# Will this change to a Trainium2 kernel pass its check?

The kernel runs 3 model parts in a row (f5, fnetb, gmlpl) on the 8 cores of one Trainium2 chip. It is written with Tile and Bass and kept as a source tree under src/, which a build step joins into one file. The check builds it, runs it in the instruction-level simulator with the race detector on, and compares the outputs with a reference. The source before the change passes.

## The change

~~~diff
--- a/src/f5/attention.py
+++ b/src/f5/attention.py
@@ -67,11 +67,12 @@
             last = nc.tensor.transpose(out[:, i * 128 : (i + 1) * 128], b.mix[:, 3 * half + i, :], self.consts.eye)
         s.wait(nc.vector, s.up("pe", last))
         self.line = s.up("dve", nc.vector.tensor_copy(b.mixT[:, half * HALF : (half + 1) * HALF], out))
-def attend(nc, arena, b, consts, s):
+def attend(nc, arena, b, consts, s, late):
     at = Attention(nc, arena, b, consts, s)
     ahead = iter([(n, i) for n in range(UNITS) for i in range(3)] + [None] * AHEAD)
     for _ in range(AHEAD):
         at.maximum(*next(ahead))
+    late(nc, arena, s, b)
     for n in range(UNITS):
         at.row(n)
         for i in range(3):
@@ -87,5 +88,5 @@
         at.mix(UNITS - 1, i)
     at.turn(1)
     s.keep(b.q0[:, :], b.q1[:, :], b.k0[:, :], b.k1[:, :], b.v[:, :, :, :], b.pT[:, :, :, :], b.mix[:, :, :], b.mixT[:, :], b.negmax16[:, :], b.rsum[:, :, :],
-           consts.all[:, :], *arena.banks(*range(8)), by="pe act dve")
+           consts.all[:, :], *arena.banks(*range(8)), by="pe act dve pool")
 
--- a/src/f5/project.py
+++ b/src/f5/project.py
@@ -39,39 +39,33 @@
         for k in range(KD):
             last = nc.tensor.matmul(out[:, i * 128 : (i + 1) * 128], b.hT[:, k, a * 128 : (a + 1) * 128], b.wv[:, k, :], start=k == 0, stop=k == KD - 1)
     return s.up("pe", last)
-def keep_values(nc, arena, s, b, marks):
-    for g in range(2):
-        dst = b.v[:, 3 * g : 3 * g + 3, :, 0:E]
-        src = arena.bank(6 + g, 384).rearrange("p (i h e) -> p i h e", i=3, h=2)
-        bv = b.bv[:, :].rearrange("p (h e) -> p h e", h=2).unsqueeze(1).broadcast_to([128, 3, 2, E])
-        s.wait(nc.vector, marks[g])
-        last = s.up("dve", nc.vector.tensor_tensor(dst, src, bv, ALU.add))
-    return last
-def raw(nc, arena, s, b, cols, done):
-    return [s.up("act", activate(nc, arena, s, b, cols, part, h, done)) for part in range(2) for h in range(2)]
-def activate(nc, arena, s, b, cols, part, h, done):
+def keep_values(nc, arena, s, b, g, mark=None):
+    dst = b.v[:, 3 * g : 3 * g + 3, :, 0:E]
+    src = arena.bank(6 + g, 384).rearrange("p (i h e) -> p i h e", i=3, h=2)
+    bv = b.bv[:, :].rearrange("p (h e) -> p h e", h=2).unsqueeze(1).broadcast_to([128, 3, 2, E])
+    s.wait(nc.vector, mark)
+    return s.up("dve", nc.vector.tensor_tensor(dst, src, bv, ALU.add))
+def raw(nc, arena, s, b, cols, part, h, done):
     dst, bias = ((b.qraw, "b_q"), (b.kraw, "b_k"))[part]
     s.wait(nc.scalar, done[2 * part + h])
-    return nc.scalar.activation(dst[:, h * HALF : (h + 1) * HALF], arena.bank(2 * part + h, HALF), ACTF.Identity, bias=cols.col(bias), scale=1.0)
-def swap(nc, arena, s, b, consts, made, part, free):
-    src, done = (b.qraw, b.kraw)[part], []
-    for h in range(2):
-        s.wait(nc.tensor, made[2 * part + h], free[h])
-        out = arena.bank((4, 0)[part] + h, HALF)
-        done.append(s.up("pe", nc.tensor.matmul(out, consts.swap, src[:, h * HALF : (h + 1) * HALF], start=True, stop=True)))
-    return done
-def rotate(nc, arena, s, b, swapped, part):
+    ins = nc.scalar.activation(dst[:, h * HALF : (h + 1) * HALF], arena.bank(2 * part + h, HALF), ACTF.Identity, bias=cols.col(bias), scale=1.0)
+    return s.up("act", ins)
+def swap(nc, arena, s, b, consts, part, h, made, free=None):
+    src = (b.qraw, b.kraw)[part]
+    s.wait(nc.tensor, made, free)
+    return s.up("pe", nc.tensor.matmul(arena.bank((4, 2)[part] + h, HALF), consts.swap, src[:, h * HALF : (h + 1) * HALF], start=True, stop=True))
+def sine(nc, arena, s, b, part, h, mark):
+    tmp, at = (b.rot, b.rot2)[part], slice(h * HALF, (h + 1) * HALF)
+    s.wait(nc.vector, mark)
+    return s.up("dve", nc.vector.tensor_tensor(tmp[:, at], arena.bank((4, 2)[part] + h, HALF), b.sinT[:, at], ALU.mult))
+def rotated(nc, s, b, part, at, mark):
     src, tmp = ((b.qraw, b.rot), (b.kraw, b.rot2))[part]
-    for h in range(2):
-        at = slice(h * HALF, (h + 1) * HALF)
-        s.wait(nc.vector, swapped[h])
-        sine = s.up("dve", nc.vector.tensor_tensor(tmp[:, at], arena.bank((4, 0)[part] + h, HALF), b.sinT[:, at], ALU.mult))
-    turned = s.up("dve", nc.vector.tensor_tensor(src[:, :], src[:, :], b.cosT[:, :], ALU.mult))
+    turned = s.up("dve", nc.vector.tensor_tensor(src[:, at], src[:, at], b.cosT[:, at], ALU.mult))
     dsts = ((b.q0, b.q1), (b.k0, b.k1))[part]
     for engine in (nc.vector, nc.gpsimd):
-        s.wait(engine, sine, turned)
-    s.up("dve", nc.vector.tensor_tensor(dsts[0][0:E, :], tmp[0:E, :], src[0:E, :], ALU.add))
-    s.up("pool", nc.gpsimd.tensor_tensor(dsts[1][E:, :], tmp[E:, :], src[E:, :], ALU.add))
+        s.wait(engine, mark, turned)
+    s.up("pool", nc.gpsimd.tensor_tensor(dsts[1][E:, at], tmp[E:, at], src[E:, at], ALU.add))
+    return s.up("dve", nc.vector.tensor_tensor(dsts[0][0:E, at], tmp[0:E, at], src[0:E, at], ALU.add))
 def prepare(nc, s, b):
     fills = ((b.v[:, :, :, E : E + 1], 1.0), (b.q0[E:, :], 0.0), (b.k0[E:, :], 0.0), (b.k0[E : E + 1, :], 1.0),
              (b.q1[0:E, :], 0.0), (b.k1[0:E, :], 0.0), (b.k1[0:1, :], 1.0))
@@ -81,18 +75,24 @@
     prepare(nc, s, b)
     marks = hidden(nc, arena, s, b, stream)
     done = queries_and_keys(nc, arena, s, b, marks)
-    made = raw(nc, arena, s, b, cols, done)
-    first = values(nc, arena, s, b, marks, 0)
-    q = swap(nc, arena, s, b, consts, made, 0, marks[4:6])
-    second = values(nc, arena, s, b, marks, 1)
-    k = swap(nc, arena, s, b, consts, made, 1, made[0:2])
-    s.wait(nc.tensor, made[3])
-    s.up("pe", warm(nc, arena, consts, 2, WARM_ROPE))
-    rotate(nc, arena, s, b, q, 0)
-    rotate(nc, arena, s, b, k, 1)
-    s.wait(nc.tensor, keep_values(nc, arena, s, b, (first, second)))
-    modulate.turn_gates(nc, s, b, consts, arena.bank(6, 128, rows=48))
-    s.keep(b.hT[:, :, :], b.wq[:, :, :], b.wk[:, :, :], b.wv[:, :, :], b.qraw[:, :], b.kraw[:, :], b.rot[:, :], b.rot2[:, :], b.q0[:, :], b.q1[:, :], b.k0[:, :], b.k1[:, :],
-           b.v[:, :, :, :], by="pe act dve pool")
+    k_raw = [raw(nc, arena, s, b, cols, 1, h, done) for h in range(2)]
+    q_raw = [raw(nc, arena, s, b, cols, 0, h, done) for h in range(2)]
+    gates = modulate.turn_gates(nc, s, b, consts, arena.bank(5, 128, rows=48))
+    values(nc, arena, s, b, marks, 0)
+    k = [swap(nc, arena, s, b, consts, 1, h, k_raw[h]) for h in range(2)]
+    q = [swap(nc, arena, s, b, consts, 0, h, q_raw[h], (None, gates)[h]) for h in range(2)]
+    v = values(nc, arena, s, b, marks, 1)
+    warm(nc, arena, consts, 0, WARM_ROPE)
+    sine(nc, arena, s, b, 1, 0, k[0])
+    rotated(nc, s, b, 1, slice(0, T), sine(nc, arena, s, b, 1, 1, k[1]))
+    rotated(nc, s, b, 0, slice(0, HALF), sine(nc, arena, s, b, 0, 0, q[0]))
+    sine(nc, arena, s, b, 0, 1, q[1])
+    keep_values(nc, arena, s, b, 1, v)
+    s.keep(b.hT[:, :, :], b.wq[:, :, :], b.wk[:, :, :], b.wv[:, :, :], b.qraw[:, :], b.kraw[:, :], b.rot[:, :], b.rot2[:, :], b.q0[:, :], b.q1[:, :],
+           b.k0[:, :], b.k1[:, :], b.v[:, :, :, :], by="pe act dve pool")
     s.keep(b.mod[:, :, :], b.cosT[:, :], b.sinT[:, :], b.bv[:, :], cols.cols[:, :], consts.all[:, :], consts.raw[:, :], *arena.banks(*range(8)), by="pe act dve")
+def late(nc, arena, s, b):
+    rotated(nc, s, b, 0, slice(HALF, T), None)
+    keep_values(nc, arena, s, b, 0)
+    s.keep(b.qraw[:, :], b.rot[:, :], b.cosT[:, :], b.bv[:, :], by="dve pool")
 
--- a/src/schedule.py
+++ b/src/schedule.py
@@ -35,9 +35,8 @@
     stream.load([w_mod[0], x[2], w_mod[1]])
     stream.load([(dst[:, :, :], chunks(ins["f5_w_" + n])) for n, dst in (("q", b.wq), ("k", b.wk), ("v", b.wv))])
     stream.load([(b.bv[:, :], ins["f5_b_v"].partition_broadcast(128)), *consts.late(nc)])
-def own_loads(stream, b, f, ins, me):
-    stream.together([(b.x_own[BLOCK * i : BLOCK * (i + 1), :], ins["f5_x"][bass.ds(me * BLOCK + 256 * (2 - i), BLOCK), :]) for i in range(3)])
-    stream.together(loads.token_tables(f, ins, me, 2 * (me // 2) + (me + 1) % 2))
+def own_rows(b, ins, me):
+    return [(b.x_own[BLOCK * i : BLOCK * (i + 1), :], ins["f5_x"][bass.ds(me * BLOCK + 256 * (2 - i), BLOCK), :]) for i in range(3)]
 def blocks_of(out, rows, n):
     return [(out[256 * (n - 1 - k) : 256 * (n - k), :].rearrange("(c i) d -> c i d", i=BLOCK), rows[:, BLOCK * k : BLOCK * (k + 1), :]) for k in range(n)]
 def gmlp_loads(stream, g, own, ins, me):
@@ -88,11 +87,12 @@
             stream.together([(b.rows[0:1, n * D : (n + 1) * D], ins[w].unsqueeze(0)) for n, w in enumerate(("f5_b_o", "f5_b_down"))])
             modulate.gates(nc, b, scratch)
             me = nc.sync.partition_id()
-            own_loads(stream, b, f, ins, me)
+            stream.together(own_rows(b, ins, me))
+            with sections.open("attention", "pe act dve pool") as s:
+                attention.attend(nc, arena, b, consts, s, project.late)
+            stream.together(loads.token_tables(f, ins, me, 2 * (me // 2) + (me + 1) % 2))
             stream.hold()
             stream.load(b.w_down.loads(ins["f5_w_down"]) + weights[0][0:1])
-            with sections.open("attention", "pe act dve") as s:
-                attention.attend(nc, arena, b, consts, s)
             with sections.open("tables", "pe act pool") as s:
                 tables.turn(nc, arena, s, f, consts, 6)
             keep_warm(nc, arena, sections, consts, 4, WARM_MIX)
~~~

## Review

Nothing has been printed yet beyond the change itself. The change reorders the projection, moves the rotation of half of the queries and a value add into the attention section, and moves the loads of the token tables. Which files make up src/, so that the owners of sections, semaphores and memory can be opened?

~~~text
$ wc -l src/*
    1 src/NAME
  206 src/build.py
   33 src/common/arena.py
   20 src/common/columns.py
   46 src/common/consts.py
   42 src/common/exchange.py
   24 src/common/norm.py
   26 src/common/pieces.py
   40 src/common/section.py
   28 src/common/stream.py
   11 src/common/warm.py
   90 src/f5/attention.py
    8 src/f5/config.py
   37 src/f5/ffn.py
   39 src/f5/front.py
   29 src/f5/ln1.py
   35 src/f5/modulate.py
   27 src/f5/norm2.py
   30 src/f5/oproj.py
   31 src/f5/plan.py
   97 src/f5/project.py
   24 src/f5/rope.py
   12 src/f5/tail.py
    6 src/fnetb/config.py
   32 src/fnetb/ffn.py
   17 src/fnetb/layer.py
   11 src/fnetb/loads.py
   33 src/fnetb/mix.py
   28 src/fnetb/norm1.py
   24 src/fnetb/norm2.py
   24 src/fnetb/plan.py
   13 src/fnetb/tables.py
   19 src/fnetb/vectors.py
    6 src/gmlpl/config.py
   51 src/gmlpl/gate.py
   15 src/gmlpl/norm.py
   16 src/gmlpl/plan.py
   49 src/gmlpl/project.py
   22 src/gmlpl/tables.py
   19 src/gmlpl/total.py
   15 src/main.py
  160 src/schedule.py
 1496 total
~~~

The result listed 42 or so source files, 1496 lines together, with the section helper in src/common/section.py and the projection in src/f5/project.py. What does src/f5/project.py look like up to line 78 before the change, and what waits does each step have?

~~~text
$ cat -n src/f5/project.py | sed -n '1,78p'
1	from concourse import mybir
2	from src.f5 import modulate
3	from src.common.warm import warm
4	from src.f5.config import E, KD, KT, T, WARM_ROPE
5	from src.f5.rope import by_position, by_row
6	ALU, ACTF = mybir.AluOpType, mybir.ActivationFunctionType
7	HALF = T // 2
8	BY_ACT = (1, 4, 6)
9	def hidden(nc, arena, s, b, stream):
10	    ready = modulate.one_plus(nc, s, b)
11	    s.wait(nc.vector, ready)
12	    stream.step(nc.vector)
13	    s.wait(nc.scalar, ready)
14	    mod, marks = modulate.flat(b), []
15	    for k in range(KD):
16	        dst, src = by_position(b.hT[:, k, :]), by_row(arena.bank16(k, T))
17	        shift, scale = mod[:, k : k + 1], mod[:, 8 + k : 9 + k]
18	        if k in BY_ACT:
19	            marks.append(s.up("act", nc.scalar.activation(dst, src, ACTF.Identity, bias=shift, scale=scale)))
20	        else:
21	            marks.append(s.up("dve", nc.vector.tensor_scalar(dst, src, scale, shift, ALU.mult, ALU.add)))
22	    return marks
23	def queries_and_keys(nc, arena, s, b, marks):
24	    s.wait(nc.tensor, *marks[0:4])
25	    done = []
26	    for k in range(KD):
27	        s.wait(nc.tensor, marks[k])
28	        for part in range(2):
29	            for h in range(2):
30	                ins = nc.tensor.matmul(arena.bank(2 * part + h, HALF), (b.wq, b.wk)[part][:, k, :], b.hT[:, k, h * HALF : (h + 1) * HALF], start=k == 0, stop=k == KD - 1)
31	                if k == KD - 1:
32	                    done.append(s.up("pe", ins))
33	    return done
34	def values(nc, arena, s, b, marks, g):
35	    out = arena.bank(6 + g, 384)
36	    s.wait(nc.tensor, marks[6 + g])
37	    for i in range(3):
38	        a = 3 * g + i
39	        for k in range(KD):
40	            last = nc.tensor.matmul(out[:, i * 128 : (i + 1) * 128], b.hT[:, k, a * 128 : (a + 1) * 128], b.wv[:, k, :], start=k == 0, stop=k == KD - 1)
41	    return s.up("pe", last)
42	def keep_values(nc, arena, s, b, marks):
43	    for g in range(2):
44	        dst = b.v[:, 3 * g : 3 * g + 3, :, 0:E]
45	        src = arena.bank(6 + g, 384).rearrange("p (i h e) -> p i h e", i=3, h=2)
46	        bv = b.bv[:, :].rearrange("p (h e) -> p h e", h=2).unsqueeze(1).broadcast_to([128, 3, 2, E])
47	        s.wait(nc.vector, marks[g])
48	        last = s.up("dve", nc.vector.tensor_tensor(dst, src, bv, ALU.add))
49	    return last
50	def raw(nc, arena, s, b, cols, done):
51	    return [s.up("act", activate(nc, arena, s, b, cols, part, h, done)) for part in range(2) for h in range(2)]
52	def activate(nc, arena, s, b, cols, part, h, done):
53	    dst, bias = ((b.qraw, "b_q"), (b.kraw, "b_k"))[part]
54	    s.wait(nc.scalar, done[2 * part + h])
55	    return nc.scalar.activation(dst[:, h * HALF : (h + 1) * HALF], arena.bank(2 * part + h, HALF), ACTF.Identity, bias=cols.col(bias), scale=1.0)
56	def swap(nc, arena, s, b, consts, made, part, free):
57	    src, done = (b.qraw, b.kraw)[part], []
58	    for h in range(2):
59	        s.wait(nc.tensor, made[2 * part + h], free[h])
60	        out = arena.bank((4, 0)[part] + h, HALF)
61	        done.append(s.up("pe", nc.tensor.matmul(out, consts.swap, src[:, h * HALF : (h + 1) * HALF], start=True, stop=True)))
62	    return done
63	def rotate(nc, arena, s, b, swapped, part):
64	    src, tmp = ((b.qraw, b.rot), (b.kraw, b.rot2))[part]
65	    for h in range(2):
66	        at = slice(h * HALF, (h + 1) * HALF)
67	        s.wait(nc.vector, swapped[h])
68	        sine = s.up("dve", nc.vector.tensor_tensor(tmp[:, at], arena.bank((4, 0)[part] + h, HALF), b.sinT[:, at], ALU.mult))
69	    turned = s.up("dve", nc.vector.tensor_tensor(src[:, :], src[:, :], b.cosT[:, :], ALU.mult))
70	    dsts = ((b.q0, b.q1), (b.k0, b.k1))[part]
71	    for engine in (nc.vector, nc.gpsimd):
72	        s.wait(engine, sine, turned)
73	    s.up("dve", nc.vector.tensor_tensor(dsts[0][0:E, :], tmp[0:E, :], src[0:E, :], ALU.add))
74	    s.up("pool", nc.gpsimd.tensor_tensor(dsts[1][E:, :], tmp[E:, :], src[E:, :], ALU.add))
75	def prepare(nc, s, b):
76	    fills = ((b.v[:, :, :, E : E + 1], 1.0), (b.q0[E:, :], 0.0), (b.k0[E:, :], 0.0), (b.k0[E : E + 1, :], 1.0),
77	             (b.q1[0:E, :], 0.0), (b.k1[0:E, :], 0.0), (b.k1[0:1, :], 1.0))
78	    for dst, value in fills:
~~~

The lines showed every step up to line 78: swap waits at line 59 on the activations and on a free mark, and hidden reads bank16(k) for each k. The helper behind s.up, s.wait and s.keep has not been printed yet, and every wait in the changed lines passes through it. What does src/common/section.py do with a wait on None, a keep and the closing of a section?

~~~text
$ cat -n src/common/section.py | sed -n '1,40p'
1	from contextlib import contextmanager
2	LINES = ("pe", "act", "dve", "pool", "dma")
3	class Section:
4	    def __init__(self, sems):
5	        self.sems, self.count, self.done, self.kept = sems, dict.fromkeys(sems, 0), {}, []
6	    def up(self, line, ins, *final):
7	        step = 16 if line == "dma" else 1
8	        self.count[line] += step
9	        ins.then_inc(self.sems[line], step)
10	        mark = (self.sems[line], self.count[line])
11	        if final:
12	            self.done.setdefault(mark, []).extend(final)
13	        return mark
14	    def wait(self, engine, *marks):
15	        for mark in marks:
16	            if mark is not None:
17	                engine.wait_ge(*mark)
18	    def keep(self, *tensors, by):
19	        self.kept.append((tensors, by))
20	    def close(self):
21	        for line, n in self.count.items():
22	            if n:
23	                self.done.setdefault((self.sems[line], n), [])
24	        for tensors, by in self.kept:
25	            for line in by.split():
26	                self.done[(self.sems[line], self.count[line])].extend(tensors)
27	class Sections:
28	    def __init__(self, tc):
29	        self.tc, self.turn = tc, dict.fromkeys(LINES, 0)
30	        self.sems = {line: [tc.alloc_semaphore(f"{line}_{i}") for i in range(2)] for line in LINES}
31	    @contextmanager
32	    def open(self, name, lines):
33	        sems = {}
34	        for line in lines.split():
35	            sems[line] = self.sems[line][self.turn[line] % 2]
36	            self.turn[line] += 1
37	        s = Section(sems)
38	        with self.tc.tile_critical(name=name, done=s.done):
39	            yield s
40	            s.close()
~~~

The helper showed that wait skips None, that each line has two semaphores taken in turn, and that kept tensors are tied to the last count of each line named in by. Taking pool in attention shifts that turn for later sections. The late work reads b.qraw, b.rot, b.cosT and b.bv in attention. Where does src/f5/plan.py place these tensors, and what shares their bytes?

~~~text
$ cat -n src/f5/plan.py | sed -n '1,31p'
1	from src.common.arena import BF16, F32, Region
2	from src.common.pieces import Cols, Rows
3	from src.f5.config import D, E, FF, KD, KF, KT, OWN, T
4	class Buffers:
5	    def __init__(self, arena, zones):
6	        def lay(region, **tensors):
7	            for name, (shape, dtype) in tensors.items():
8	                setattr(self, name, arena.place("f5_" + name, region.take(shape, dtype), shape, dtype))
9	        def rest(region):
10	            return Region(region.next, region.end - region.next)
11	        region = Region(*zones["ffn"])
12	        self.w_up = Cols(arena, region, "f5_w_up", [128, KD, FF], 4)
13	        self.w_down = Rows(arena, region, "f5_w_down", [128, KF, D], 4)
14	        self.w_o = Rows(arena, Region(*zones["proj"]), "f5_w_o", [128, KD, D], 2)
15	        front = Region(*zones["front"])
16	        lay(front, wq=([128, KD, 128], BF16), wk=([128, KD, 128], BF16), wv=([128, KD, 128], BF16), hT=([128, KD, T], BF16))
17	        region = rest(front)
18	        self.x = Rows(arena, region, "f5_x", [128, KT, D], 3)
19	        self.w_mod = Rows(arena, region, "f5_w_mod", [128, KD, 768], 2)
20	        lay(rest(front), qraw=([128, T], BF16), kraw=([128, T], BF16), rot=([128, T], BF16), rot2=([128, T], BF16),
21	            q0=([128, T], BF16), q1=([128, T], BF16), k0=([128, T], BF16), k1=([128, T], BF16),
22	            v=([128, KT, 2, E + 1], BF16), pT=([128, 2, KT, T // 2], BF16),
23	            mix=([128, KT, 128], BF16), mixT=([128, T], BF16), mixR=([128, KD, OWN], BF16))
24	        lay(rest(front), hidT=([128, KF, OWN], BF16), y=([OWN, 768], BF16), y_rest=([OWN, 256], BF16))
25	        lay(Region(*zones["front"]), rows=([128, 2 * D], BF16), x1=([OWN, D], F32), xn1=([OWN, D], BF16), h2T=([128, KD, OWN], BF16))
26	        lay(Region(zones["fnet"][0] + 4096, 3072), cos2=([128, KT, 128], BF16), sin2=([128, KT, 128], BF16))
27	        lay(Region(*zones["f5"]), cs=([128, 2, KT, 32], BF16), cosT=([128, T], BF16), sinT=([128, T], BF16), bv=([128, 128], BF16),
28	            x_own=([OWN, D], BF16), gates=([OWN, 2, D], F32),
29	            nbias=([128, KT, 1], F32), mod_own=([128, 6], F32), mod=([128, 8, 6], F32), modT=([48, 128], F32),
30	            silu=([128, 8], F32), silu16=([128, 8], BF16), stats=([128, KT, 2, 6], F32), mv=([128, KT, 2], F32),
31	            rstd=([128, KT, 1], F32), negmax16=([128, 2 * KT], BF16), rsum=([128, 3, 1], F32))
~~~

The plan puts qraw at the start of the rest of front and cosT and bv in the f5 zone, apart from x_own. What does src/f5/modulate.py do in turn_gates and gates, and with which marks and banks?

~~~text
$ cat -n src/f5/modulate.py | sed -n '1,35p'
1	from concourse import mybir
2	from src.f5.config import KD
3	ALU, ACTF = mybir.AluOpType, mybir.ActivationFunctionType
4	def silu_cond(nc, s, b, cols):
5	    cond = cols.col("cond", 0, KD)
6	    s.wait(nc.scalar, cols.ready)
7	    s.wait(nc.vector, s.up("act", nc.scalar.activation(b.silu[:, :], cond, ACTF.Tanh, scale=0.5)))
8	    s.wait(nc.vector, s.up("dve", nc.vector.tensor_scalar(b.silu[:, :], b.silu[:, :], 1.0, 0.5, ALU.add, ALU.mult)))
9	    return s.up("dve", nc.vector.tensor_tensor(b.silu16[:, :], b.silu[:, :], cond, ALU.mult))
10	def product(nc, s, b, out, half):
11	    first = half * KD // 2
12	    for j in range(6):
13	        for k in range(first, first + KD // 2):
14	            last = nc.tensor.matmul(out[:, j : j + 1], b.w_mod[k][:, j * 128 : (j + 1) * 128], b.silu16[:, k : k + 1], start=k == first, stop=k == first + KD // 2 - 1)
15	    return s.up("pe", last)
16	def own(nc, s, b, outs, marks, bias):
17	    s.wait(nc.vector, marks[0])
18	    s.wait(nc.vector, s.up("dve", nc.vector.tensor_tensor(b.mod_own[:, :], outs[0], bias, ALU.add)))
19	    s.wait(nc.vector, marks[1])
20	    return s.up("dve", nc.vector.tensor_tensor(b.mod_own[:, :], outs[1], b.mod_own[:, :], ALU.add), b.mod_own[:, :])
21	def flat(b):
22	    return b.mod[:, :, :].rearrange("p r c -> p (r c)")
23	def one_plus(nc, s, b):
24	    pair = b.mod[:, :, :].rearrange("p r c -> p (r c)").rearrange("p (m k) -> p m k", k=KD)
25	    for m in (1, 4):
26	        last = s.up("dve", nc.vector.tensor_scalar_add(pair[:, m, :], pair[:, m, :], 1.0))
27	    return last
28	def turn_gates(nc, s, b, consts, out):
29	    s.wait(nc.vector, s.up("pe", nc.tensor.transpose(out, flat(b), consts.eye32)))
30	    return s.up("dve", nc.vector.tensor_copy(b.modT[:, :], out), b.modT[:, :])
31	def gates(nc, b, scratch):
32	    nc.sync.dma_start(out=scratch[:, :], in_=b.modT[:, :])
33	    for i, m in enumerate((2, 5)):
34	        row = scratch[8 * m : 8 * m + 8, :].rearrange("k p -> (k p)")
35	        nc.sync.dma_start(out=b.gates[:, i, :], in_=row.partition_broadcast(b.gates.shape[0]))
~~~

turn_gates frees bank 5 by a DVE mark. Attention now runs the late work after its first four maxima. What are the waits, banks and tensors of src/f5/attention.py, above all before the first unit and for the second half of the queries?

~~~text
$ cat -n src/f5/attention.py | sed -n '1,80p'
1	from concourse import mybir
2	from src.f5.config import E, KT, SCALE, T
3	ALU, ACTF, AX = mybir.AluOpType, mybir.ActivationFunctionType, mybir.AxisListType
4	HALF = T // 2
5	UNITS = 4
6	AHEAD = 4
7	class Attention:
8	    def __init__(self, nc, arena, b, consts, s):
9	        self.nc, self.arena, self.b, self.consts, self.s = nc, arena, b, consts, s
10	        self.top, self.spent, self.made, self.eaten = [], [], [], []
11	        self.line = self.mixed = None
12	    def operands(self, n):
13	        b, h = self.b, n % 2
14	        return ((b.q0, b.k0), (b.q1, b.k1))[h] + ((E, 0)[h],)
15	    def maximum(self, n, i):
16	        nc, s, b, (q, k, _) = self.nc, self.s, self.b, self.operands(n)
17	        m, a = len(self.top), 3 * (n // 2) + i
18	        out = self.arena.bank(2 * (m % 2), T)
19	        if m >= 2:
20	            s.wait(nc.tensor, self.top[m - 2])
21	        for at, size in ((0, 512), (512, 256)):
22	            last = nc.tensor.matmul(out[:, at : at + size], q[:, a * 128 : (a + 1) * 128], k[:, at : at + size], start=True, stop=True)
23	        s.wait(nc.vector, s.up("pe", last))
24	        self.top.append(s.up("dve", nc.vector.tensor_reduce(b.negmax16[:, m : m + 1], out, AX.X, ALU.max, negate=True)))
25	    def row(self, n):
26	        nc, s, b, (q, _, row) = self.nc, self.s, self.b, self.operands(n)
27	        line = self.arena.bank(7, HALF)[row : row + 1, :]
28	        s.wait(nc.tensor, self.line)
29	        s.wait(nc.tensor, self.top[3 * n + 2])
30	        for i in range(3):
31	            last = nc.tensor.matmul(line[:, i * 128 : (i + 1) * 128], b.negmax16[:, 3 * n + i : 3 * n + i + 1], self.consts.eye, start=True, stop=True)
32	        s.wait(nc.scalar, s.up("pe", last))
33	        half = n // 2
34	        self.line = s.up("act", nc.scalar.copy(q[row : row + 1, half * HALF : (half + 1) * HALF], line))
35	    def weight(self, n, a):
36	        nc, s, b, (q, k, _) = self.nc, self.s, self.b, self.operands(n)
37	        w, half = len(self.spent), n // 2
38	        out = self.arena.bank(4 + w % 2, HALF)
39	        if a == 0:
40	            s.wait(nc.tensor, self.line)
41	        if w >= 2:
42	            s.wait(nc.tensor, self.spent[w - 2])
43	        s.wait(nc.scalar, s.up("pe", nc.tensor.matmul(out, k[:, a * 128 : (a + 1) * 128], q[:, half * HALF : (half + 1) * HALF], start=True, stop=True)))
44	        if a == 0 and n >= 2:
45	            s.wait(nc.scalar, self.eaten[n - 2])
46	        self.spent.append(s.up("act", nc.scalar.activation(b.pT[:, n % 2, a, :], out, ACTF.Exp, scale=SCALE)))
47	    def mix(self, n, i):
48	        nc, s, b, h, half = self.nc, self.s, self.b, n % 2, n // 2
49	        out = self.arena.bank(6, 3 * (E + 1))
50	        if i == 0:
51	            s.wait(nc.tensor, self.spent[6 * n + 5], self.mixed)
52	        for a in range(KT):
53	            last = nc.tensor.matmul(out[:, i * (E + 1) : (i + 1) * (E + 1)], b.pT[:, n % 2, a, i * 128 : (i + 1) * 128], b.v[:, a, h, :], start=a == 0, stop=a == KT - 1)
54	        if i < 2:
55	            return
56	        self.eaten.append(s.up("pe", last))
57	        o = out.rearrange("p (i e) -> p i e", i=3)
58	        s.wait(nc.vector, self.eaten[n])
59	        s.wait(nc.vector, s.up("dve", nc.vector.reciprocal(b.rsum[:, :, :], o[:, :, E : E + 1])))
60	        dst = b.mix[:, 3 * half : 3 * half + 3, h * E : (h + 1) * E]
61	        self.mixed = s.up("dve", nc.vector.tensor_tensor(dst, o[:, :, 0:E], b.rsum[:, :, :].broadcast_to([128, 3, E]), ALU.mult))
62	    def turn(self, half):
63	        nc, s, b = self.nc, self.s, self.b
64	        out = self.arena.bank16(7, HALF)
65	        s.wait(nc.tensor, self.mixed, self.line)
66	        for i in range(3):
67	            last = nc.tensor.transpose(out[:, i * 128 : (i + 1) * 128], b.mix[:, 3 * half + i, :], self.consts.eye)
68	        s.wait(nc.vector, s.up("pe", last))
69	        self.line = s.up("dve", nc.vector.tensor_copy(b.mixT[:, half * HALF : (half + 1) * HALF], out))
70	def attend(nc, arena, b, consts, s):
71	    at = Attention(nc, arena, b, consts, s)
72	    ahead = iter([(n, i) for n in range(UNITS) for i in range(3)] + [None] * AHEAD)
73	    for _ in range(AHEAD):
74	        at.maximum(*next(ahead))
75	    for n in range(UNITS):
76	        at.row(n)
77	        for i in range(3):
78	            at.weight(n, 2 * i)
79	            at.weight(n, 2 * i + 1)
80	            if n:
~~~

Lines 18 to 46 showed maxima and weights waiting on DVE, ACT and PE marks, with no pool mark read so far. Hazards: the pool write of q1's second half, the unmarked warm, bank 6, the pool parity, the moved loads. What do lines 80 to 90 wait on?

~~~text
$ cat -n src/f5/attention.py | sed -n '70,90p'
70	def attend(nc, arena, b, consts, s):
71	    at = Attention(nc, arena, b, consts, s)
72	    ahead = iter([(n, i) for n in range(UNITS) for i in range(3)] + [None] * AHEAD)
73	    for _ in range(AHEAD):
74	        at.maximum(*next(ahead))
75	    for n in range(UNITS):
76	        at.row(n)
77	        for i in range(3):
78	            at.weight(n, 2 * i)
79	            at.weight(n, 2 * i + 1)
80	            if n:
81	                at.mix(n - 1, i)
82	            maximum = next(ahead)
83	            if maximum:
84	                at.maximum(*maximum)
85	    at.turn(0)
86	    for i in range(3):
87	        at.mix(UNITS - 1, i)
88	    at.turn(1)
89	    s.keep(b.q0[:, :], b.q1[:, :], b.k0[:, :], b.k1[:, :], b.v[:, :, :, :], b.pT[:, :, :, :], b.mix[:, :, :], b.mixT[:, :], b.negmax16[:, :], b.rsum[:, :, :],
90	           consts.all[:, :], *arena.banks(*range(8)), by="pe act dve")
~~~

Lines 12 to 90 showed that the attention steps after the insertion wait on no pool mark, so q1's second half may be read on PE at maximum (3, 0) while Pool still writes it. The entry and exit of a critical section decide whether the late work and the warm matmul are covered at the boundaries. Which pages of docs describe tile_critical and its done marks?

~~~text
$ grep -rnE 'tile_critical|done=' docs
(library or docs, not printed)
~~~

The search pointed to lines 118 to 160 of docs/trainium-docs/programming-models/02-tile.md for critical sections. It showed that Tile adds no waits between the instructions of a section's body and that with done= the ordering is shared by Tile and the kernel. What do those lines say about entry waits and semaphore reuse?

~~~text
$ cat -n docs/trainium-docs/programming-models/02-tile.md | sed -n '116,176p'
(library or docs, not printed)
~~~

Lines 118 to 176 showed that Tile adds no wait between instructions of one body and that, with done=, a body instruction waits for earlier work on its own tensors, while code behind the section waits for the listed counts where it depends on how the body used a listed tensor. So the missing pool wait stays the kernel's own task. Which zones do the tensors of src/fnetb/plan.py lie in?

~~~text
$ grep -rnE 'def |zones|Region|lay\(|=\(\[' src/fnetb/plan.py
1:from src.common.arena import BF16, F32, Region
5:    def __init__(self, arena, zones):
6:        def lay(region, **tensors):
9:        first, second = Region(*zones["fnet"]), Region(*zones["ffn"])
10:        lay(first, cosd=([128, KD, D], BF16), sind=([128, KD, D], BF16))
13:        lay(Region(zones["f5"][0], 4096), ct_rows=([128, 2, SLOTS * 128], BF16), ct_turn=([128, 2, SLOTS, 128], BF16))
14:        lay(Region(*zones["proj"]), rows=([1, 5 * D], BF16), ga=([128, D], BF16), gb=([128, D], BF16), bb=([128, D], BF16))
15:        lay(Region(*zones["act"]), x0=([128, SLOTS, D], BF16), uT=([128, KD, 2 * MINE], BF16), z=([128, D], F32), zn=([128, D], BF16),
16:            xT=([128, KD, MINE], BF16), hT=([128, KF, MINE], BF16), part0=([128, HALF_D], BF16), part1=([128, HALF_D], BF16),
17:            recv0=([128, HALF_D], BF16), recv1=([128, HALF_D], BF16), res=([128, D], F32))
18:        lay(Region(*zones["front"]), spare=([128, 2 * HALF_FF], BF16), x2=([128, D], F32), bab=([128, D], F32), spare2=([128, D], F32),
19:            nx16=([128, D], BF16), xp=([128, D], BF16), x1=([128, SLOTS, D], BF16))
20:        lay(Region(*zones["small"]), stats=([128, 2, 6], F32), mv=([128, 2], F32), rstd=([128, 1], F32), nbias=([128, 1], F32),
21:            stats2=([128, 2, 6], F32), mv2=([128, 2], F32), rstd2=([128, 1], F32))
22:        self.ct = arena.place("fn_ct", zones["ct"][0], [128, SLOTS, 2, MINE], BF16)
~~~

The plan put ct_rows at the start of the f5 zone, where the plan of f5 begins with cs. The moved loads come from token_tables. Which destinations does src/fnetb/loads.py give in token_tables, so that their bytes can be compared with cosT, qraw, rot and bv?

~~~text
$ cat -n src/fnetb/loads.py | sed -n '1,11p'
1	from concourse import bass
2	from src.common.stream import chunks
3	def token_tables(f, ins, pid, sibling):
4	    out = []
5	    for part, name in enumerate(("cos_t", "sin_t")):
6	        for r, (core, block) in enumerate(((pid, 1), (pid, 0), (sibling, 1), (sibling, 0))):
7	            out.append((f.ct_rows[32 * r : 32 * r + 32, part, :], ins["fnetb_" + name][bass.ds(core * 32 + 256 * block, 32), :]))
8	    return out
9	def weights(f, ins, i):
10	    table = [(dst[:, :, :], chunks(ins["fnetb_" + n])) for n, dst in (("cos_d", f.cosd), ("sin_d", f.sind))] if i == 0 else []
11	    return table + f.up[i].loads(ins[f"fnetb_w_m{i}up"]) + f.down[i].loads(ins[f"fnetb_w_m{i}down"])
~~~

The destinations are in ct_rows. The columns that the late add and maximum (3, 0) share depend on T, and the rows that Pool writes on E. Which values does src/f5/config.py give to T and E?

~~~text
$ grep -rnE = src/f5/config.py
1:T, D, FF, HEADS, E = 768, 1024, 2048, 16, 64
2:CORES = 8
3:OWN, BLOCK, BLOCKS = 96, 32, 3
4:KD, KF, KT = D // 128, FF // 128, T // 128
5:EPS = 1e-6
6:SCALE = 0.125
7:PER_CORE = D // CORES
8:WARM_MOD, WARM_ROPE, WARM_MIX, WARM_NORM, WARM_END = 60, 12, 14, 16, 0
~~~

config.py gives T 768, E 64. HALF is 768 // 2 = 384, and maximum (3, 0) has a = 3 * (3 // 2) + 0 = 3, so it reads q1 from column 3 * 128 = 384. Is the unwaited Pool write what the check reports?

## Verdict

1. The change moves the second query half's last rotation and the value add of bank 6 into attention, after four maxima; token tables load afterwards.
2. Before, Pool wrote q1 in project, whose keep listed q1 under pool, so attention's accesses waited. Now rotated writes q1[E:, HALF:T] inside attention, where Tile adds no waits between the body's own instructions.
3. Weightiest risk: PE maximum (3, 0), m = 9, reads q1 from column 384 after waiting for DVE mark top[7] (lines 19 to 22). Late drops the returned DVE mark, the Pool mark goes nowhere, and attention.py lines 1 to 90 wait on no Pool mark. DVE order does not cover Pool, and the keep by pool acts after the body. This should fire.
4. q0 and v: maximum (2, 0) waits for top[4], and row(1) waits for top[5] before mix(0); both reductions follow late on DVE, so these and bank 6 close.
5. Project banks: k swaps wait for k_raw on banks 2 and 3; q swap 1 waits for gates on bank 5; bank 0's warm follows the q_raw[0] wait and precedes maximum (0, 0) on PE. This is closed.
6. ct_rows overlies cosT; the keep in late lists cosT and bv, and at the edges of a body with done= Tile orders accesses to aliases, tensors that alloc_sbuf_tensor_at placed on shared bytes under different names. This is closed.
7. Pool's turn shifts, but with done= the core's own increment of a listed semaphore is held until the count of the previous section on it is complete. The collectives in exchange.py were not read; that part remains open at low weight.

Forecast: data race.

## The check

~~~text
tile_stack_f5_fnetb_gmlpl.py: 40 modules, 1332 lines
E   concourse.bass_interp.WorkerRaceCondition: Worker process crashed during simulation: 1 (exit code 1), 2 (exit code 1), 3 (exit code 1), 4 (exit code 1), 5 (exit code 1), 6 (exit code 1), 7 (exit code 1), 8 (exit code 1)
E   Worker 1 raised bass_rust.RaceCondition: Single-core race (core 0)
E   READ(timed_kernel/f5_q1_131) without proper synchronization with prior op WRITE(timed_kernel/f5_q1_131) which is Pool instruction #26, but this READ is only synchronized with Pool instructions through #24.
E   Prior Instruction I-873 :  PL TensorTensor wait:S[Pool_88]>=1 out=[dt.bfloat16@timed_kernel/f5_q1_131_set+49536:[[768, 64], [1, 384]]] in=[dt.bfloat16@timed_kernel/f5_rot_128_set+49536:[[768, 64], [1, 384]], dt.bfloat16@timed_kernel/f5_qraw_126_set+49536:[[768, 64], [1, 384]]] op=AluOpType.add  update:S[pool_0]++1 layer=timed_kernel
E   Current Instruction I-986 :  PE Matmult wait:S[dve_0]>=49 out=[dt.float32@banks1_set:[[1024, 128], [1, 512]]] in=[dt.bfloat16@timed_kernel/f5_k1_133_set:[[768, 128], [1, 512]], dt.bfloat16@timed_kernel/f5_q1_131_set+384:[[768, 128], [1, 128]]] start_tensor_calc=True stop_tensor_calc=True tile_size=(128, 128) tile_position=(0, 0)  layer=timed_kernel
E   Prior WRITE AP: PhysicalAccessPattern(ap=[[768, 64], [1, 384]], offset=49536, dtype=dt.bfloat16, dynamic_ap_info=None, memref='timed_kernel/f5_q1_131', memsetref='timed_kernel/f5_q1_131_set', shape_register=None, bass_ap=None)
E   Current READ AP: PhysicalAccessPattern(ap=[[768, 128], [1, 128]], offset=384, dtype=dt.bfloat16, dynamic_ap_info=None, memref='timed_kernel/f5_q1_131', memsetref='timed_kernel/f5_q1_131_set', shape_register=None, bass_ap=None)
E   Shadow view of prior WRITE:522
E   Shadow view of current READ:273
E   Prior Instruction Traceback:
E     File "test_sim_stack_f5_fnetb_gmlpl.py", line 1161, in test_tile_stack_f5_fnetb_gmlpl
E       _rtest()
E     File "test_sim_stack_f5_fnetb_gmlpl.py", line 867, in test_tile_stack_f5_fnetb_gmlpl
E       _ret = tile_stack_f5_fnetb_gmlpl_kernel(tc, ins, outs)
E     File "src/main.py:15, in tile_stack_f5_fnetb_gmlpl_kernel
E       schedule__run(tc, ins, outs)
E     File "src/schedule.py:92, in schedule__run
E       f5_attention__attend(nc, arena, b, consts, s, f5_project__late)
E     File "src/f5/attention.py:75, in f5_attention__attend
E       late(nc, arena, s, b)
E     File "src/f5/project.py:95, in f5_project__late
E       f5_project__rotated(nc, s, b, 0, slice(f5_project__HALF, f5_config__T), None)
E     File "src/f5/project.py:67, in f5_project__rotated
E       s.up("pool", nc.gpsimd.tensor_tensor(dsts[1][f5_config__E:, at], tmp[f5_config__E:, at], src[f5_config__E:, at], f5_project__ALU.add))
E   Current Instruction Traceback:
E     File "test_sim_stack_f5_fnetb_gmlpl.py", line 1161, in test_tile_stack_f5_fnetb_gmlpl
E       _rtest()
E     File "test_sim_stack_f5_fnetb_gmlpl.py", line 867, in test_tile_stack_f5_fnetb_gmlpl
E       _ret = tile_stack_f5_fnetb_gmlpl_kernel(tc, ins, outs)
E     File "src/main.py:15, in tile_stack_f5_fnetb_gmlpl_kernel
E       schedule__run(tc, ins, outs)
E     File "src/schedule.py:92, in schedule__run
E       f5_attention__attend(nc, arena, b, consts, s, f5_project__late)
E     File "src/f5/attention.py:85, in f5_attention__attend
E       at.maximum(*maximum)
E     File "src/f5/attention.py:22, in maximum
E       last = nc.tensor.matmul(out[:, at : at + size], q[:, a * 128 : (a + 1) * 128], k[:, at : at + size], start=True, stop=True)
E   caused by RuntimeError: in instruction I-986: OpDebugInfo(OpDebugInfoData { op_name: None, tensorizer_id: None, filename: Some("tile_stack_f5_fnetb_gmlpl.py"), lineno: Some(376), bass_funcname: Some("f5_attention__Attention.maximum"), kernel_name: Some("test_tile_stack_f5_fnetb_gmlpl:timed_kernel"), 
E   (The other workers' errors are in this exception's `raised`, and on stderr.)
1 failed
~~~

## Finding the cause

The output answered yes: the race detector names the Pool add that writes q1 from project.py line 67 and the PE matmul from maximum at attention.py line 22, reached from line 85. What are the exact lines of rotated and late in the changed src/f5/project.py, so that the Pool mark can be passed on?

~~~text
$ cat -n src/f5/project.py | sed -n '55,97p'
55	    s.wait(nc.tensor, made, free)
56	    return s.up("pe", nc.tensor.matmul(arena.bank((4, 2)[part] + h, HALF), consts.swap, src[:, h * HALF : (h + 1) * HALF], start=True, stop=True))
57	def sine(nc, arena, s, b, part, h, mark):
58	    tmp, at = (b.rot, b.rot2)[part], slice(h * HALF, (h + 1) * HALF)
59	    s.wait(nc.vector, mark)
60	    return s.up("dve", nc.vector.tensor_tensor(tmp[:, at], arena.bank((4, 2)[part] + h, HALF), b.sinT[:, at], ALU.mult))
61	def rotated(nc, s, b, part, at, mark):
62	    src, tmp = ((b.qraw, b.rot), (b.kraw, b.rot2))[part]
63	    turned = s.up("dve", nc.vector.tensor_tensor(src[:, at], src[:, at], b.cosT[:, at], ALU.mult))
64	    dsts = ((b.q0, b.q1), (b.k0, b.k1))[part]
65	    for engine in (nc.vector, nc.gpsimd):
66	        s.wait(engine, mark, turned)
67	    s.up("pool", nc.gpsimd.tensor_tensor(dsts[1][E:, at], tmp[E:, at], src[E:, at], ALU.add))
68	    return s.up("dve", nc.vector.tensor_tensor(dsts[0][0:E, at], tmp[0:E, at], src[0:E, at], ALU.add))
69	def prepare(nc, s, b):
70	    fills = ((b.v[:, :, :, E : E + 1], 1.0), (b.q0[E:, :], 0.0), (b.k0[E:, :], 0.0), (b.k0[E : E + 1, :], 1.0),
71	             (b.q1[0:E, :], 0.0), (b.k1[0:E, :], 0.0), (b.k1[0:1, :], 1.0))
72	    for dst, value in fills:
73	        s.wait(nc.gpsimd, s.up("pool", nc.gpsimd.memset(dst, value)))
74	def run(nc, arena, s, b, cols, consts, stream):
75	    prepare(nc, s, b)
76	    marks = hidden(nc, arena, s, b, stream)
77	    done = queries_and_keys(nc, arena, s, b, marks)
78	    k_raw = [raw(nc, arena, s, b, cols, 1, h, done) for h in range(2)]
79	    q_raw = [raw(nc, arena, s, b, cols, 0, h, done) for h in range(2)]
80	    gates = modulate.turn_gates(nc, s, b, consts, arena.bank(5, 128, rows=48))
81	    values(nc, arena, s, b, marks, 0)
82	    k = [swap(nc, arena, s, b, consts, 1, h, k_raw[h]) for h in range(2)]
83	    q = [swap(nc, arena, s, b, consts, 0, h, q_raw[h], (None, gates)[h]) for h in range(2)]
84	    v = values(nc, arena, s, b, marks, 1)
85	    warm(nc, arena, consts, 0, WARM_ROPE)
86	    sine(nc, arena, s, b, 1, 0, k[0])
87	    rotated(nc, s, b, 1, slice(0, T), sine(nc, arena, s, b, 1, 1, k[1]))
88	    rotated(nc, s, b, 0, slice(0, HALF), sine(nc, arena, s, b, 0, 0, q[0]))
89	    sine(nc, arena, s, b, 0, 1, q[1])
90	    keep_values(nc, arena, s, b, 1, v)
91	    s.keep(b.hT[:, :, :], b.wq[:, :, :], b.wk[:, :, :], b.wv[:, :, :], b.qraw[:, :], b.kraw[:, :], b.rot[:, :], b.rot2[:, :], b.q0[:, :], b.q1[:, :],
92	           b.k0[:, :], b.k1[:, :], b.v[:, :, :, :], by="pe act dve pool")
93	    s.keep(b.mod[:, :, :], b.cosT[:, :], b.sinT[:, :], b.bv[:, :], cols.cols[:, :], consts.all[:, :], consts.raw[:, :], *arena.banks(*range(8)), by="pe act dve")
94	def late(nc, arena, s, b):
95	    rotated(nc, s, b, 0, slice(HALF, T), None)
96	    keep_values(nc, arena, s, b, 0)
97	    s.keep(b.qraw[:, :], b.rot[:, :], b.cosT[:, :], b.bv[:, :], by="dve pool")
~~~

The wait belongs on PE ahead of the maxima that read the late columns. What are the exact lines of attend in the changed src/f5/attention.py around the call of late and the later maxima?

~~~text
$ cat -n src/f5/attention.py | sed -n '70,92p'
70	def attend(nc, arena, b, consts, s, late):
71	    at = Attention(nc, arena, b, consts, s)
72	    ahead = iter([(n, i) for n in range(UNITS) for i in range(3)] + [None] * AHEAD)
73	    for _ in range(AHEAD):
74	        at.maximum(*next(ahead))
75	    late(nc, arena, s, b)
76	    for n in range(UNITS):
77	        at.row(n)
78	        for i in range(3):
79	            at.weight(n, 2 * i)
80	            at.weight(n, 2 * i + 1)
81	            if n:
82	                at.mix(n - 1, i)
83	            maximum = next(ahead)
84	            if maximum:
85	                at.maximum(*maximum)
86	    at.turn(0)
87	    for i in range(3):
88	        at.mix(UNITS - 1, i)
89	    at.turn(1)
90	    s.keep(b.q0[:, :], b.q1[:, :], b.k0[:, :], b.k1[:, :], b.v[:, :, :, :], b.pT[:, :, :, :], b.mix[:, :, :], b.mixT[:, :], b.negmax16[:, :], b.rsum[:, :, :],
91	           consts.all[:, :], *arena.banks(*range(8)), by="pe act dve pool")
~~~

The lines showed that rotated hands back the DVE mark of q0 at line 68, that late drops it at line 95, and that attend calls late at line 75 and takes the later maxima at line 85. The patch hands the Pool mark to attend and waits on PE before maximum (3, 0). Does the check then pass?

The message names Pool's add into q1[64:128, 384:768] (project.py line 67, called from late at line 95) and PE's matmul of maximum, which reads q1 from column 384 and waits for dve_0 at 49 alone. Only Pool instructions through #24 were ordered before that read, while the write is #26. The read is maximum (3, 0), since a = 3 * (3 // 2) + 0 = 3 and 3 * 128 = 384. Its wait is a reduction on DVE, and DVE does not wait for Pool's add. Moving the second query half from project, where keep listed q1 under pool, into attention at line 75 removed the order; late returns no mark and attend waits for none.

~~~diff
--- a/src/f5/attention.py
+++ b/src/f5/attention.py
@@ -72,7 +72,7 @@
     ahead = iter([(n, i) for n in range(UNITS) for i in range(3)] + [None] * AHEAD)
     for _ in range(AHEAD):
         at.maximum(*next(ahead))
-    late(nc, arena, s, b)
+    filled = late(nc, arena, s, b)
     for n in range(UNITS):
         at.row(n)
         for i in range(3):
@@ -81,6 +81,8 @@
             if n:
                 at.mix(n - 1, i)
             maximum = next(ahead)
+            if maximum == (UNITS - 1, 0):
+                s.wait(nc.tensor, filled)
             if maximum:
                 at.maximum(*maximum)
     at.turn(0)
--- a/src/f5/project.py
+++ b/src/f5/project.py
@@ -64,8 +64,8 @@
     dsts = ((b.q0, b.q1), (b.k0, b.k1))[part]
     for engine in (nc.vector, nc.gpsimd):
         s.wait(engine, mark, turned)
-    s.up("pool", nc.gpsimd.tensor_tensor(dsts[1][E:, at], tmp[E:, at], src[E:, at], ALU.add))
-    return s.up("dve", nc.vector.tensor_tensor(dsts[0][0:E, at], tmp[0:E, at], src[0:E, at], ALU.add))
+    s.up("dve", nc.vector.tensor_tensor(dsts[0][0:E, at], tmp[0:E, at], src[0:E, at], ALU.add))
+    return s.up("pool", nc.gpsimd.tensor_tensor(dsts[1][E:, at], tmp[E:, at], src[E:, at], ALU.add))
 def prepare(nc, s, b):
     fills = ((b.v[:, :, :, E : E + 1], 1.0), (b.q0[E:, :], 0.0), (b.k0[E:, :], 0.0), (b.k0[E : E + 1, :], 1.0),
              (b.q1[0:E, :], 0.0), (b.k1[0:E, :], 0.0), (b.k1[0:1, :], 1.0))
@@ -92,7 +92,8 @@
            b.k0[:, :], b.k1[:, :], b.v[:, :, :, :], by="pe act dve pool")
     s.keep(b.mod[:, :, :], b.cosT[:, :], b.sinT[:, :], b.bv[:, :], cols.cols[:, :], consts.all[:, :], consts.raw[:, :], *arena.banks(*range(8)), by="pe act dve")
 def late(nc, arena, s, b):
-    rotated(nc, s, b, 0, slice(HALF, T), None)
+    filled = rotated(nc, s, b, 0, slice(HALF, T), None)
     keep_values(nc, arena, s, b, 0)
     s.keep(b.qraw[:, :], b.rot[:, :], b.cosT[:, :], b.bv[:, :], by="dve pool")
+    return filled
 
~~~

The check likely passes. PE waits for the Pool mark before maximum (3, 0), so that read and the later PE reads of q1 follow the add. A race hidden behind this one is the remaining risk.

~~~text
tile_stack_f5_fnetb_gmlpl.py: 40 modules, 1335 lines
Relative error of output 0 in the simulator: 2.444e-03
Relative error of output 1 in the simulator: 4.543e-03
Relative error of output 2 in the simulator: 6.082e-03
1 passed
~~~

The fix was run again with one part left out at a time (lines of the changed kernel):
- src/f5/attention.py:75: needed; without it: E   NameError: name 'filled' is not defined
- src/f5/attention.py:84: needed; without it: E   concourse.bass_interp.WorkerRaceCondition: Worker process crashed during simulation: 1 (exit code 1), 2 (exit code 1), 3 (exit code 1), 4 (exit code 1), 5 (exit code 1), 6 (exit code 1), 7 (exit c
- src/f5/project.py:67: needed; without it: E   concourse.bass_interp.WorkerRaceCondition: Worker process crashed during simulation: 1 (exit code 1), 2 (exit code 1), 3 (exit code 1), 4 (exit code 1), 5 (exit code 1), 6 (exit code 1), 7 (exit c
- src/f5/project.py:95: needed; without it: E   NameError: name 'filled' is not defined
- src/f5/project.py:98: needed; without it: E   concourse.bass_interp.WorkerRaceCondition: Worker process crashed during simulation: 1 (exit code 1), 2 (exit code 1), 3 (exit code 1), 4 (exit code 1), 5 (exit code 1), 6 (exit code 1), 7 (exit c

## Why

In src/f5/project.py, the changed late calls rotated inside the attention section, where Pool adds into q1[64:128, 384:768]. In src/f5/attention.py, maximum (3, 0) reads q1 from column 384 on PE; its matmul waits for dve_0 at 49, not for Pool's mark on pool_0. The run raised RaceCondition: the read was synchronized with Pool through #24, while the write is #26. With late returning Pool's mark and PE waiting for it before maximum (3, 0), the check passed; without that wait it ended in WorkerRaceCondition, though the cut message names no tile.

Here PE's read of q1's second half failed when Pool wrote it in the same section and PE waited for DVE's mark alone, and held when PE waited for Pool's mark or the write lay in project, whose keep lists q1 under pool.

Read before the verdict: src/f5/project.py:1-78, src/common/section.py:1-40, src/f5/plan.py:1-31, src/f5/modulate.py:1-35, src/f5/attention.py:1-80, src/f5/attention.py:70-90, docs/trainium-docs/programming-models/02-tile.md:116-176, src/fnetb/loads.py:1-11.
